# Will this change to a Trainium2 kernel pass its check?

The kernel runs 3 model parts in a row (gemma, jetmoe, whisper) on the 8 cores of one Trainium2 chip. It is written with Tile and Bass and kept as a source tree under src/, which a build step joins into one file. The check builds it, runs it in the instruction-level simulator with the race detector on, and compares the outputs with a reference. The source before the change passes.

## The change

~~~diff
--- /dev/null
+++ b/src/common/pipeline.py
@@ -0,0 +1,42 @@
+from src.common.kernel import ALU
+from src.common.order import mm
+def held(tiles):
+    return [getattr(t, "tile", t) for t in tiles]
+class Semaphores:
+    def __init__(self, tc, name, sets):
+        self.sets = [[tc.alloc_semaphore(f"{name}{n}{part}") for part in ("a", "b", "act", "out")] for n in range(sets)]
+        self.turns = 0
+    def next(self):
+        n, use = self.turns % len(self.sets), self.turns // len(self.sets) + 1
+        self.turns += 1
+        return (*self.sets[n], use)
+def group(k, out, pairs, sem):
+    pairs = list(pairs)
+    for n, (lhsT, rhs) in enumerate(pairs):
+        last = k.nc.tensor.matmul(out, lhsT, rhs, start=n == 0, stop=n == len(pairs) - 1)
+    last.then_inc(sem, 1)
+    return len(pairs)
+def gated(k, sems, gate, up, func, act, out, tiles, one_bank=False):
+    nc = k.nc
+    a, b, acted, done, use = sems.next()
+    with k.tc.tile_critical(name="gated", done={(done, 1): held(tiles)}):
+        n = group(k, *gate, a) + group(k, *up, b)
+        nc.scalar.wait_ge(b if one_bank else a, use)
+        nc.scalar.activation(act, gate[0], func).then_inc(acted, 1)
+        nc.vector.wait_ge(acted, use)
+        nc.vector.wait_ge(b, use)
+        nc.vector.tensor_tensor(out, act, up[0], ALU.mult).then_inc(done, 1)
+    yield mm(n, gate[0].shape[-1])
+def copied(k, sems, ps, pairs, out, tiles):
+    nc = k.nc
+    a, _, _, done, use = sems.next()
+    with k.tc.tile_critical(name="copied", done={(done, 1): held(tiles)}):
+        n = group(k, ps, pairs, a)
+        if sems.turns % 2:
+            nc.scalar.wait_ge(a, use)
+            nc.scalar.copy(out, ps).then_inc(done, 1)
+        else:
+            nc.vector.wait_ge(a, use)
+            nc.vector.tensor_copy(out, ps).then_inc(done, 1)
+    yield mm(n, ps.shape[-1])
+
--- a/src/common/stream.py
+++ b/src/common/stream.py
@@ -1,41 +1,58 @@
 from src.common.arena import width
 SEMAPHORES = 12
 PACKET = 13000
+class Place:
+    def __init__(self, name, shape, dtype, sources):
+        self.name, self.shape, self.dtype, self.sources = name, shape, dtype, sources
+        self.tile, self.span, self.released = None, None, False
+    def __getitem__(self, index):
+        assert self.tile is not None, f"{self.name} is used before the ring has room for it"
+        return self.tile[index]
 class Stream:
     def __init__(self, tc, arena, span):
         self.tc, self.nc, self.arena = tc, tc.nc, arena
         self.base, self.size = arena.spans[span]
         self.cursor, self.turn = 0, 0
+        self.waiting, self.live = [], []
         self.sems = [tc.alloc_semaphore(f"stream{n}") for n in range(SEMAPHORES)]
     def room(self, name, shape, dtype):
-        t = self._next(name, shape, dtype)
-        self.nc.vector.memset(t[0:1, 0, 0:1], 0.0)
-        return t
-    def _take(self, shape, dtype):
-        need = width(dtype)
-        for n in shape[1:]:
-            need *= n
-        need = (need + 63) // 64 * 64
-        if self.cursor + need > self.size:
-            self.cursor = 0
-        self.cursor += need
-        return self.base + self.cursor - need
-    def _next(self, name, shape, dtype):
-        return self.arena.raw(name, shape, dtype, self._take(shape, dtype))
+        return self.load(name, shape, dtype)
     def load(self, name, shape, dtype, *sources):
-        t = self._next(name, shape, dtype)
+        place = Place(name, shape, dtype, sources)
+        self.waiting.append(place)
+        return place
+    def release(self, *places):
+        for p in places:
+            p.released = True
+        self.live = [p for p in self.live if not p.released]
+        self.go_on()
+    def go_on(self):
+        while self.waiting:
+            place = self.waiting[0]
+            need = width(place.dtype)
+            for n in place.shape[1:]:
+                need *= n
+            need = (need + 63) // 64 * 64
+            at = self.cursor if self.cursor + need <= self.size else 0
+            if any(at < p.span[1] and p.span[0] < at + need for p in self.live):
+                return
+            self.cursor = at + need
+            place.span = (at, at + need)
+            place.tile = self.arena.raw(place.name, place.shape, place.dtype, self.base + at)
+            self.live.append(self.waiting.pop(0))
+            if place.sources:
+                self._start(place)
+    def _start(self, place):
+        t, done, n = place.tile, {}, 0
         sem = self.sems[self.turn % len(self.sems)]
         self.turn += 1
-        done = {}
         with self.tc.tile_critical(name="stream", done=done):
-            n = 0
-            for s in sources:
-                out, in_ = (s[0](t), s[1]) if isinstance(s, tuple) else (t[: shape[0]], s)
-                for a, b in self._pieces(in_, dtype):
+            for s in place.sources:
+                out, in_ = (s[0](t), s[1]) if isinstance(s, tuple) else (t[: place.shape[0]], s)
+                for a, b in self._pieces(in_, place.dtype):
                     self.nc.sync.dma_start(out=out[:, a:b], in_=in_[:, a:b]).then_inc(sem, 16)
                     n += 1
             done[(sem, 16 * n)] = [t]
-        return t
     @staticmethod
     def _pieces(source, dtype):
         rows = source.shape[1]
--- a/src/gemma/ffn.py
+++ b/src/gemma/ffn.py
@@ -1,15 +1,18 @@
 from src.common.arena import BF16, F32
-from src.common.kernel import ACT, ALU
-from src.common.order import mm
+from src.common.kernel import ACT
+from src.common.pipeline import copied, gated
 from src.common.rows import moving
 from src.gemma.config import D, FT, KT, TOK
 CHUNK = 384
-def to_rows(k, innerT, weight, i, send, columns):
+def to_rows(k, sems, innerT, weight, i, send, columns, last=False):
     for n in range(columns.start, columns.stop, CHUNK):
         ps = k.acc([128, CHUNK])
         blocks = [weight(f, n) for f in range(innerT.shape[1])]
-        yield from k.steps(ps[:], ((innerT[:, f, i * 128 : (i + 1) * 128], w) for f, w in enumerate(blocks)), CHUNK, 9)
-        k.evac(send[:, n - columns.start : n - columns.start + CHUNK], ps[:])
+        pairs = [(innerT[:, f, i * 128 : (i + 1) * 128], w) for f, (w, _) in enumerate(blocks)]
+        tiles = [innerT, ps, send, blocks[0][1]]
+        yield from copied(k, sems, ps[:], pairs, send[:, n - columns.start : n - columns.start + CHUNK], tiles)
+        if last:
+            k.stream.release(blocks[0][1])
 def load_hidden(k):
     blocks = []
     for b in range(3):
@@ -22,19 +25,14 @@
 def load_down(k):
     src = k.ins["gemma_w_down"].rearrange("(f p) d -> p f d", p=128)
     blocks = [k.stream.load("g_down", [128, FT, CHUNK], BF16, src[:, :, n : n + CHUNK]) for n in range(0, D, CHUNK)]
-    return lambda f, n: blocks[n // CHUNK][:, f, :]
-def hidden(k, hT, blocks, fs, tiles, hid):
-    nc, n = k.nc, 128 * len(tiles)
+    return lambda f, n: (blocks[n // CHUNK][:, f, :], blocks[n // CHUNK])
+def hidden(k, sems, hT, blocks, fs, tiles, hid):
+    n = 128 * len(tiles)
     at = slice(tiles.start * 128, tiles.stop * 128)
     for f in fs:
         b, j = divmod(f, 3)
-        cut = slice(j * 128, j * 128 + 128)
-        banks = []
-        for w in blocks[b]:
-            ps = k.acc([128, TOK])
-            yield from k.steps(ps[:, 0:n], ((w[:, kt, cut], moving(hT, kt, tiles)) for kt in range(KT)), n)
-            banks.append(ps)
+        g, u = k.acc([128, TOK]), k.acc([128, TOK])
+        product = [(ps[:, 0:n], [(w[:, kt, j * 128 : j * 128 + 128], moving(hT, kt, tiles)) for kt in range(KT)]) for ps, w in zip((g, u), blocks[b])]
         t = k.place("g_gelu", [128, TOK], F32, at=2048 * (f % 2))
-        nc.scalar.activation(t[:, 0:n], banks[0][:, 0:n], ACT.Gelu_apprx_tanh)
-        nc.vector.tensor_tensor(hid[:, f, at], t[:, 0:n], banks[1][:, 0:n], ALU.mult)
+        yield from gated(k, sems, *product, ACT.Gelu_apprx_tanh, t[:, 0:n], hid[:, f, at], [hT, *blocks[b], g, u, t, hid])
 
--- a/src/gemma/layer.py
+++ b/src/gemma/layer.py
@@ -1,5 +1,6 @@
 from src.common.arena import BF16
 from src.common.order import Event
+from src.common.pipeline import Semaphores
 from src.gemma import attention, ffn, front, qkv, stages
 from src.gemma.config import BLOCKS, D, FT, KT, TT
 SCATTERED, GATHERED = 8000, 6000
@@ -14,6 +15,7 @@
         self.send = [k.place("send", [128, D], BF16, at=4608 * (i % 2)) for i in range(8)]
         self.recv = [k.place("recv", [128, D], BF16, at=4608 * (i % 4)) for i in range(8)]
         self.hT = k.place("g_hT", [128, TT, 8, 288], BF16)
+        self.copies = Semaphores(k.tc, "copy", 3)
         self.ready = [Event() for _ in range(TT)]
         self.done = [Event() for _ in range(TT)]
     def load(self):
@@ -44,12 +46,13 @@
         def rows_out(i):
             attention.mix(k, p[i], self.v, f.rs, i, self.mixT)
             yield 1000
-            yield from ffn.to_rows(k, self.mixT, lambda f, n: self.wo[:, f, n : n + ffn.CHUNK], i, self.send[i], range(D))
+            yield from ffn.to_rows(k, self.copies, self.mixT, lambda f, n: (self.wo[:, f, n : n + ffn.CHUNK], self.wo), i, self.send[i], range(D))
             landed = round1.scatter(self.recv[i][:], self.send[i][:])
             k.line.spawn(self.middle(i, landed, round1), rank=1, delay=SCATTERED)
         for i in (0, 1):
             f.squares(i)
             yield from f.transpose(i, self.cols)
+            k.stream.release(f.x[i])
         f.scales(0)
         for i in (0, 1):
             yield from qkv.values(k, self.wv, f.xT[0], i, self.v)
@@ -58,21 +61,25 @@
         for i in (2, 3):
             f.squares(i)
             yield from f.transpose(i, self.cols)
+            k.stream.release(f.x[i])
         p.update(attention.weights(k, self.qT, self.kT, self.mask, (0, 1)))
         yield 600
         for i in (2, 3):
             yield from qkv.values(k, self.wv, f.xT[1], i, self.v)
+        k.stream.release(self.wv)
         f.scales(1)
         yield from rows_out(0)
         yield from rows_out(1)
         yield from qkv.fill(k, self.tabs, f.rs, 1)
         yield from group(1)
+        k.stream.release(self.wk, self.wq, *f.xT)
         yield from meanwhile(range(0, 4))
         p.update(attention.weights(k, self.qT, self.kT, self.mask, (2, 3)))
         yield 1200
         yield from meanwhile(range(4, 10))
         yield from rows_out(2)
         yield from rows_out(3)
+        k.stream.release(self.wo)
     def middle(self, i, landed, round1):
         k = self.k
         landed()
@@ -83,17 +90,18 @@
         arrivals[0]()
         k.line.fire(self.ready[i], 0)
     def inner(self):
-        args = (self.k, self.hT, self.blocks)
+        args = (self.k, self.k.gates, self.hT, self.blocks)
         yield self.ready[1]
         yield from ffn.hidden(*args, range(0, 3), range(0, 2), self.hid)
         yield self.ready[3]
-        yield from ffn.hidden(*args, range(0, 3), range(2, 4), self.hid)
-        yield from ffn.hidden(*args, range(3, FT), range(0, 4), self.hid)
+        for b in range(FT // 3):
+            yield from ffn.hidden(*args, range(3 * b, 3 * b + 3), range(0 if b else 2, 4), self.hid)
+            self.k.stream.release(*self.blocks[b])
     def outer(self, round2, after, last):
         k = self.k
         for i in range(TT):
             send, recv = self.send[4 + i], self.recv[4 + i]
-            yield from ffn.to_rows(k, self.hid, self.down, i, send, range(D))
+            yield from ffn.to_rows(k, self.copies, self.hid, self.down, i, send, range(D), i == TT - 1)
             landed = round2.scatter(recv[:], send[:])
             if i == TT - 1:
                 last()
--- a/src/jetmoe/experts.py
+++ b/src/jetmoe/experts.py
@@ -1,6 +1,7 @@
 from src.common.arena import BF16, F32
-from src.common.kernel import ACT, ALU
+from src.common.kernel import ACT
 from src.common.order import mm
+from src.common.pipeline import gated
 from src.jetmoe.config import BLOCK, CAP, D, FT, INNER, KT, SLOT_TILES
 def load(k):
     gate_up, down = [], []
@@ -15,16 +16,14 @@
         down.append(k.stream.load("m_down", [128, FT, w], BF16, src))
     return [gate_up[n : n + 2] for n in range(0, len(gate_up), 2)], down
 def hidden(k, hgT, blocks, hid, fs):
-    nc = k.nc
     for f in fs:
         b, at = divmod(f, 3)
         ps = k.acc([128, 2, CAP])
-        for n, w in enumerate(blocks[b]):
-            k.matmuls(ps[:, n, :], ((w[:, kt, at * 128 : at * 128 + 128], hgT[:, kt, :]) for kt in range(KT)))
+        product = [(ps[:, n, :], [(w[:, kt, at * 128 : at * 128 + 128], hgT[:, kt, :]) for kt in range(KT)]) for n, w in enumerate(blocks[b])]
         t = k.place("m_act", [128, CAP], F32, at=640 * (f % 2))
-        nc.scalar.activation(t[:], ps[:, 0, :], ACT.Silu)
-        nc.vector.tensor_tensor(hid[:, f, :], t[:], ps[:, 1, :], ALU.mult)
-        yield mm(2 * KT, CAP)
+        yield from gated(k, k.gates, *product, ACT.Silu, t[:], hid[:, f, :], [hgT, *blocks[b], ps, t, hid], one_bank=True)
+        if at == 2 or f == FT - 1:
+            k.stream.release(*blocks[b])
 def shrink(k, hid, down, yT, y):
     nc = k.nc
     for n in range(KT):
@@ -33,6 +32,8 @@
         k.matmuls(ps[:], ((down[b][:, f, at * 128 : at * 128 + 128], hid[:, f, :]) for f in range(FT)))
         k.evac(yT[:, n, :], ps[:])
         yield mm(FT, CAP)
+        if at == 2 or n == KT - 1:
+            k.stream.release(down[b])
         if n % 4 == 1 and n > 4:
             yield from rows(k, yT, y, n - 5)
     yield 0, 400
--- a/src/jetmoe/layer.py
+++ b/src/jetmoe/layer.py
@@ -55,6 +55,7 @@
             if hs is not None:
                 yield from shared.back(k, hs, i - 1, self.hsT)
             hs = yield from shared.product(k, turned[i], i, self.w, self.slots)
+        k.stream.release(self.w)
         k.line.fire(self.shared, 0)
         yield 0, 1000
         yield from shared.back(k, hs, TT - 1, self.hsT)
--- a/src/schedule.py
+++ b/src/schedule.py
@@ -3,6 +3,7 @@
 from src.common.arena import BF16
 from src.common.kernel import ACT, Kernel
 from src.common.order import Event, Timeline
+from src.common.pipeline import Semaphores
 from src.gemma.config import WIDTH
 from src.gemma.layer import Gemma
 from src.jetmoe.gates import Slots
@@ -15,27 +16,29 @@
     with ExitStack() as stack:
         k = Kernel(tc, stack, sbuf_map(), ins, outs)
         k.line = Timeline()
+        k.gates = Semaphores(tc, "gate", 2)
         gemma, whisper = Gemma(k), Whisper(k)
         gemma.load_vectors()
         gemma.load()
         whisper.memory.load()
+        gemma.load_ffn()
+        moe = JetMoe(k, gemma)
+        moe.load()
+        whisper.load()
+        k.stream.go_on()
         gemma.rows.load()
         slots = Slots(k)
         whisper.load_vectors()
-        gemma.load_ffn()
+        landing = [Landing(k, f"y{n}") for n in range(2)]
         zero = k.place("c_zero", [128, WIDTH], BF16)
         k.nc.vector.memset(zero[:], 0.0)
-        landing = [Landing(k, f"y{n}") for n in range(2)]
-        for one in landing:
-            one.clear(zero)
-        moe = JetMoe(k, gemma)
-        moe.load()
-        whisper.load()
         rounds = k.exchange
         def main():
             gemma.prepare()
             yield from gemma.attend(rounds.open([*gemma.recv[0:4], gemma.hT], 8), whisper.memory.turn)
             yield from whisper.remember(gemma.cols[:, 54:57])
+            for one in landing:
+                one.clear(zero)
             k.line.spawn(slots.make(k), rank=4)
             moe.slots = slots
             whisper.prepare()
@@ -47,15 +50,15 @@
             yield from moe.main(lambda: rounds.open([*moe.recv, whisper.h_all[0]], 5))
             k.preload(ACT.Sqrt)
             yield moe.finished[0]
-            yield from whisper.main(rounds.current, moe.y1[0:64, 0, :], last_round, opened, crossing)
+            yield from whisper.main(rounds.current, moe.y1[0:64, 0, :], last_round, opened, collect)
         opened = Event()
         def last_round():
             yield moe.finished[3]
             rounds.open([*whisper.buffers, *(one.rows for one in landing)], SENDS + 2)
             k.line.fire(opened, 0)
-        def crossing():
-            for n, rows in enumerate((gemma.rows.y0, moe.y1)):
-                k.line.spawn(landing[n].collect(rounds.current, rows, outs[n]), rank=4, delay=6000 * n)
+            collect(0)
+        def collect(n):
+            k.line.spawn(landing[n].collect(rounds.current, (gemma.rows.y0, moe.y1)[n], outs[n]), rank=4)
         k.line.spawn(main(), rank=5)
         with tc.manual_schedule(engines={E.PE, E.Pool, E.Activation, E.DVE}):
             k.line.run()
--- a/src/whisper/layer.py
+++ b/src/whisper/layer.py
@@ -46,7 +46,7 @@
         ps = steps.summed(k, self.recv[n], columns)
         k.nc.vector.tensor_tensor(new, ps, new, ALU.add)
         yield 1500
-    def main(self, exchange, y1, last_round, opened, crossing):
+    def main(self, exchange, y1, last_round, opened, collect):
         k, c = self.k, self.cols
         nc = k.nc
         mask = selfattn.mask(k)
@@ -63,11 +63,11 @@
         part = steps.product(k, selfattn.pairs(k, k.mixT, self.wo), 640)
         yield from self.scattered(exchange, 0, part, 640, xs[0], self.bias["b_o"], xs[1])
         yield from self.gathered(exchange, 1, xs[1], st[1], c["g_c"], c["b_c"], ACT.Exp)
-        crossing()
         yield from cross.attend(k, k.hT, self.wcq, c, self.memory.kT, self.memory.v, exchange, self.every)
         part = steps.product(k, selfattn.pairs(k, k.mixT, self.wco), D)
         yield from self.scattered(exchange, 1, part, D, xs[1], self.bias["b_co"], xs[2])
         yield from self.gathered(exchange, 2, xs[2], st[2], c["g_m"], c["b_m"], ACT.Gelu_apprx_tanh)
+        collect(1)
         hid = ffn.hidden(k, k.hT, self.up, c["b_up"])
         part = steps.product(k, ffn.pairs(hid, self.down), D)
         yield from self.scattered(exchange, 2, part, D, xs[2], self.bias["b_down"], xs[3])
--- a/src/whisper/memory.py
+++ b/src/whisper/memory.py
@@ -22,6 +22,8 @@
                 k.nc.tensor.transpose(ps[:, j, :], self.mem[:, j, kt * 128 : kt * 128 + 128], k.consts.ident[:])
             k.evac(self.memT[:, kt, :], ps[:].rearrange("p j t -> p (j t)"))
             yield mm(RT, 128)
+        if tiles.stop == KT:
+            k.stream.release(self.mem)
     def keys(self, bias):
         k = self.k
         for m, (at, n) in enumerate(TILES):
@@ -30,6 +32,7 @@
                 k.matmuls(ps[0:n, :], ((self.w[0][:, kt, at : at + n], self.memT[:, kt, c : c + 384]) for kt in range(KT)))
                 k.nc.vector.tensor_scalar(self.kT[0:n, m, c : c + 384], ps[0:n, :], bias[0:n, m : m + 1], None, ALU.add)
                 yield mm(KT, 384)
+        k.stream.release(self.w[0])
     def values(self):
         k = self.k
         for f in range(RT):
@@ -37,4 +40,5 @@
             k.matmuls(ps[:], ((self.memT[:, kt, f * 128 : f * 128 + 128], self.w[1][:, kt, :]) for kt in range(KT)))
             k.nc.vector.tensor_tensor(self.v[:, f, :], ps[:], self.bias[:], ALU.add)
             yield mm(KT, MINE)
+        k.stream.release(self.w[1], self.memT)
 
~~~

## Review

The diff replaces the stream ring's unconditional placement with waiting places, some of which their users release explicitly. The first hazard is a place that is never released or is read before it is placed. Which lines in src/ touch the stream, its room and its load, and in which files do they lie?

~~~text
$ grep -rnE 'stream|Stream|\.room\(|arena\.raw|spans|def raw' src
src/jetmoe/experts.py:11:            gate_up.append(k.stream.load(f"m_{name}", [128, KT, w], BF16, src))
src/jetmoe/experts.py:15:        down.append(k.stream.load("m_down", [128, FT, w], BF16, src))
src/jetmoe/shared.py:8:    return k.stream.load("s_gu", [128, KT, 2, SHARED], BF16, *w)
src/jetmoe/shared.py:10:    return k.stream.load("s_sd", [128, D], BF16, k.ins["jetmoe_w_sd"][0:128, :])
src/whisper/selfattn.py:7:    w = {n: k.stream.load(f"w_{n}", [128, KT, MINE], BF16, k.ins[f"whisper_w_{n}"].rearrange("(k p) f -> p k f", p=128)) for n in "qkv"}
src/whisper/selfattn.py:9:    o = k.stream.load(
src/whisper/cross.py:7:    q = k.stream.load("w_cq", [128, KT, MINE], BF16, k.ins["whisper_w_cq"].rearrange("(k p) f -> p k f", p=128))
src/whisper/cross.py:9:    o = k.stream.load(
src/whisper/memory.py:12:        k, s = self.k, self.k.stream
src/whisper/memory.py:15:        self.memT = s.room("memT", [128, KT, FRAMES], BF16)
src/whisper/ffn.py:5:    up = k.stream.load("w_up", [128, KT, HIDDEN], BF16, k.ins["whisper_w_up"].rearrange("(k p) f -> p k f", p=128))
src/whisper/ffn.py:6:    down = k.stream.load("w_down", [128, FT, D], BF16, k.ins["whisper_w_down"].rearrange("(f p) d -> p f d", p=128))
src/gemma/layer.py:20:        k, s = self.k, self.k.stream
src/gemma/layer.py:28:        self.front.room()
src/gemma/front.py:13:        self.x.append(self.k.stream.load("x", [128, D], BF16, self.k.ins["gemma_x"][i * 128 : (i + 1) * 128, :]))
src/gemma/front.py:15:        self.xT = [self.k.stream.room("xT", [128, KT, 256], BF16) for _ in range(2)]
src/gemma/ffn.py:19:            pair.append(k.stream.load(f"g_{name}", [128, KT, 384], BF16, src))
src/gemma/ffn.py:24:    blocks = [k.stream.load("g_down", [128, FT, CHUNK], BF16, src[:, :, n : n + CHUNK]) for n in range(0, D, CHUNK)]
src/common/arena.py:12:    def __init__(self, tc, stack, spans):
src/common/arena.py:13:        self.tc, self.spans = tc, spans
src/common/arena.py:19:        offset, size = self.spans[name]
src/common/arena.py:26:    def raw(self, name, shape, dtype, offset):
src/common/stream.py:4:class Stream:
src/common/stream.py:7:        self.base, self.size = arena.spans[span]
src/common/stream.py:9:        self.sems = [tc.alloc_semaphore(f"stream{n}") for n in range(SEMAPHORES)]
src/common/stream.py:24:        return self.arena.raw(name, shape, dtype, self._take(shape, dtype))
src/common/stream.py:30:        with self.tc.tile_critical(name="stream", done=done):
src/common/kernel.py:7:from src.common.stream import Stream
src/common/kernel.py:14:    def __init__(self, tc, stack, spans, ins, outs):
src/common/kernel.py:16:        self.arena = Arena(tc, stack, spans)
src/common/kernel.py:17:        self.stream = Stream(tc, self.arena, "ring")
src/plan.py:23:def stack(spans, base, items):
src/plan.py:25:        spans[name] = (base, size)
~~~

The grep listed the ring's users: jetmoe/experts.py, jetmoe/shared.py, whisper/selfattn.py, cross.py, memory.py, ffn.py, gemma/layer.py, front.py and ffn.py. The diff adds releases in gemma/layer.py, where line 20 takes the stream. In which order are the Gemma places queued, and at which step does each release fall relative to its last reader?

~~~text
$ cat -n src/gemma/layer.py | sed -n '1,80p'
1	from src.common.arena import BF16
2	from src.common.order import Event
3	from src.gemma import attention, ffn, front, qkv, stages
4	from src.gemma.config import BLOCKS, D, FT, KT, TT
5	SCATTERED, GATHERED = 8000, 6000
6	class Gemma:
7	    def __init__(self, k):
8	        self.k = k
9	        self.front, self.rows = front.Front(k), stages.Rows(k)
10	        self.qT, self.kT = (k.place(n, [128, 2, 512], BF16) for n in ("g_qT", "g_kT"))
11	        self.v = k.place("g_v", [128, TT, 256], BF16)
12	        self.mixT = k.place("g_mixT", [128, 2, 512], BF16)
13	        self.hid = k.place("g_hid", [128, FT, 512], BF16)
14	        self.send = [k.place("send", [128, D], BF16, at=4608 * (i % 2)) for i in range(8)]
15	        self.recv = [k.place("recv", [128, D], BF16, at=4608 * (i % 4)) for i in range(8)]
16	        self.hT = k.place("g_hT", [128, TT, 8, 288], BF16)
17	        self.ready = [Event() for _ in range(TT)]
18	        self.done = [Event() for _ in range(TT)]
19	    def load(self):
20	        k, s = self.k, self.k.stream
21	        w = lambda n: s.load(f"g_{n}", [128, KT, 256], BF16, k.ins[f"gemma_w_{n}"].rearrange("(k p) f -> p k f", p=128))
22	        self.front.load(0)
23	        self.front.load(1)
24	        self.wv = w("v")
25	        self.wk, self.wq = w("k"), w("q")
26	        self.front.load(2)
27	        self.front.load(3)
28	        self.front.room()
29	        self.wo = s.load("g_o", [128, 2, D], BF16, k.ins["gemma_w_o"].rearrange("(k p) d -> p k d", p=128))
30	    def load_vectors(self):
31	        self.gains = front.gains(self.k)
32	        self.tabs = qkv.tables(self.k)
33	    def prepare(self):
34	        self.cols = front.columns(self.k, self.gains)
35	        self.mask = attention.mask(self.k)
36	    def load_ffn(self):
37	        self.blocks, self.down = ffn.load_hidden(self.k), ffn.load_down(self.k)
38	    def attend(self, round1, meanwhile):
39	        k, f = self.k, self.front
40	        p = {}
41	        def group(g):
42	            for w, out in ((self.wk, self.kT), (self.wq, self.qT)):
43	                yield from qkv.rotated(k, w, f.xT[g], self.tabs, g, out)
44	        def rows_out(i):
45	            attention.mix(k, p[i], self.v, f.rs, i, self.mixT)
46	            yield 1000
47	            yield from ffn.to_rows(k, self.mixT, lambda f, n: self.wo[:, f, n : n + ffn.CHUNK], i, self.send[i], range(D))
48	            landed = round1.scatter(self.recv[i][:], self.send[i][:])
49	            k.line.spawn(self.middle(i, landed, round1), rank=1, delay=SCATTERED)
50	        for i in (0, 1):
51	            f.squares(i)
52	            yield from f.transpose(i, self.cols)
53	        f.scales(0)
54	        for i in (0, 1):
55	            yield from qkv.values(k, self.wv, f.xT[0], i, self.v)
56	        yield from qkv.fill(k, self.tabs, f.rs, 0)
57	        yield from group(0)
58	        for i in (2, 3):
59	            f.squares(i)
60	            yield from f.transpose(i, self.cols)
61	        p.update(attention.weights(k, self.qT, self.kT, self.mask, (0, 1)))
62	        yield 600
63	        for i in (2, 3):
64	            yield from qkv.values(k, self.wv, f.xT[1], i, self.v)
65	        f.scales(1)
66	        yield from rows_out(0)
67	        yield from rows_out(1)
68	        yield from qkv.fill(k, self.tabs, f.rs, 1)
69	        yield from group(1)
70	        yield from meanwhile(range(0, 4))
71	        p.update(attention.weights(k, self.qT, self.kT, self.mask, (2, 3)))
72	        yield 1200
73	        yield from meanwhile(range(4, 10))
74	        yield from rows_out(2)
75	        yield from rows_out(3)
76	    def middle(self, i, landed, round1):
77	        k = self.k
78	        landed()
79	        arrivals = []
80	        send = lambda shard: arrivals.append(round1.gather(self.hT[:, i], shard))
~~~

Gemma queues x0, x1, wv, wk, wq, x2, x3, then the rooms and wo; lines 58 to 60 read x2 and x3 last, as the patched releases require. The hazards are ring bytes whose overlap depends on raw, the memset dropped from room, the order of semaphore use, and places not yet present at first use. What does arena.raw, called in stream.py, give as ordering between overlapping tiles?

~~~text
$ cat -n src/common/arena.py | sed -n '1,60p'
1	import concourse.bass as bass
2	from concourse import mybir
3	F32 = mybir.dt.float32
4	BF16 = mybir.dt.bfloat16
5	I32 = mybir.dt.int32
6	KB = 1024
7	SBUF_BYTES = 206 * KB
8	BANK = 2 * KB
9	def width(dtype):
10	    return 2 if dtype == BF16 else 4
11	class Arena:
12	    def __init__(self, tc, stack, spans):
13	        self.tc, self.spans = tc, spans
14	        self.pool = stack.enter_context(tc.tile_pool(name="arena", bufs=1))
15	        self.banks = stack.enter_context(tc.tile_pool(name="banks", bufs=1, space=bass.MemoryType.PSUM))
16	        self.turn = {}
17	        self.count = 0
18	    def place(self, name, shape, dtype, at=0):
19	        offset, size = self.spans[name]
20	        need = width(dtype)
21	        for n in shape[1:]:
22	            need *= n
23	        assert at + need <= size, f"{name}: {at} + {need} > {size}"
24	        assert offset + size <= SBUF_BYTES, f"{name} ends at {offset + size}"
25	        return self.raw(name, shape, dtype, offset + at)
26	    def raw(self, name, shape, dtype, offset):
27	        self.count += 1
28	        full = [128, *shape[1:]]
29	        t = self.pool.tile(full, dtype, name=f"{name}_{self.count}", offset=offset)
30	        return t
31	    def bank(self, ring, shape, dtype=F32):
32	        i = self.turn.get(ring, 0)
33	        self.turn[ring] = i + 1
34	        self.count += 1
35	        return self.banks.tile([128, *shape[1:]], dtype, name=f"ps{self.count}", offset=ring[i % len(ring)] * BANK)
~~~

The first grep pointed to plan.py lines 23 to 25, where spans get their base and size, and to kernel.py line 17, which names the span "ring". Whether a place finds room depends on that size. How large is the ring, and which other spans lie beside it?

~~~text
$ cat -n src/plan.py | sed -n '1,60p'
1	from src.common.arena import KB, SBUF_BYTES
2	CONSTS = (
3	    ("c_ramp", 1024), ("c_row", 32), ("c_table", 32), ("c_zero", 768), ("c_ident", 256), ("c_ident32", 512), ("c_fold", 480), ("c_fold0", 480), ("c_fold1", 480),
4	    ("c_same", 512), ("vec_cols", 256), ("w_rows", 256), ("w_cols", 384), ("w_bv", 640), ("w_bias", 2304),
5	)
6	ROWS = (
7	    ("g_own", 3072), ("g_x1", 6144), ("g_y0", 3072), ("g_gain", 1536), ("g_row", 256), ("g_h", 1536), ("g_shard", 1152), ("row_junk", 768), ("row_sum", 1536),
8	    ("g_stat", 32),
9	)
10	SLOTS = (("m_small", 512), ("m_pick", 1280), ("m_scaled", 1280), ("m_back", 1024), ("m_hsT0", 1024), ("m_hsT1", 1024))
11	ATTENTION = (
12	    ("g_qT", 2048), ("g_kT", 2048), ("g_v", 2048), ("g_mixT", 2048), ("cosT", 2048), ("sinT", 2048), ("cos_in", 1024), ("sin_in", 1024),
13	    ("g_rot", 4096), ("g_th", 3072), ("g_p", 3072), ("g_pT", 1536), ("g_cs", 1024), ("g_soft", 128),
14	)
15	FFN = (("g_hid", 9216), ("g_gelu", 4096), ("gap", 8320), ("m_tri", 512), ("m_hs", 832), ("m_silu", 1408))
16	EXPERT = (("m_hgT", 5120), ("m_hidT", 7040), ("m_y", 8192), ("m_act", 1280), ("w_x", 4608))
17	OVERFLOW = (("o_act", 512), ("o_hid", 256), ("o_pos", 32))
18	WHISPER = (
19	    ("w_hT", 1920), ("w_qT", 576), ("w_kT", 576), ("w_v", 640), ("w_sc", 1920), ("w_p", 4608), ("w_pT", 2304), ("w_mix", 640),
20	    ("w_mixT", 576), ("w_part", 2560), ("w_hid", 960), ("w_small", 512), ("w_st", 64), ("w_tail", 192), ("w_mask", 384),
21	)
22	TRAFFIC = (("w_h", 2 * 3072), ("w_recv", 3 * 2560), ("w_every", 512))
23	def stack(spans, base, items):
24	    for name, size in items:
25	        spans[name] = (base, size)
26	        base += (size + 31) // 32 * 32
27	    return base
28	def sbuf_map():
29	    s = {}
30	    at = 0
31	    for items in (CONSTS, ROWS, SLOTS, (("w_ckT", 4608), ("w_cv", 3840), ("send", 9216), ("recv", 18432))):
32	        at = stack(s, at, items)
33	    regions = (
34	        ((("g_hT", 18432),), (("m_h_all", 18432),), (("m_recv", 16384),), TRAFFIC),
35	        (ATTENTION, FFN, EXPERT, WHISPER, (("c_tmp", 1024), ("c_tmp2", 32))),
36	    )
37	    for region in regions:
38	        at = max(stack(s, at, items) for items in region)
39	    s["c_mask"] = (s["m_hsT0"][0], 1536)
40	    s["vec_rows"] = (s["send"][0], 256)
41	    s["w_h0"] = (s["g_x1"][0], 3072)
42	    stack(s, s["w_x"][0], OVERFLOW)
43	    stack(s, stack(s, s["send"][0], (("m_send", 16384),)), (("o_w", 8192), ("o_pick", 3072)))
44	    stack(s, s["m_y"][0], (("o_down", 4096), ("o_hgT", 4096)))
45	    s["m_hT"], s["m_yT"] = (s["m_y"][0], 8192), (s["m_hgT"][0], 5120)
46	    s["g_junk"] = (s["send"][0] + 4608, 4608)
47	    s["ring"] = (at, (SBUF_BYTES - at) // 64 * 64)
48	    return s
~~~

Arena.raw makes one pool tile at a fixed offset, so ordering between overlapping tiles rests with the pool. From plan.py the ring begins at 8416+19104+6144+36096+18432+27264 = 115456 and spans 210944-115456 = 95488 bytes. The diff releases mem, w[0], w[1] and memT in whisper/memory.py. Which pieces does memory queue, in which order, and which methods read memT?

~~~text
$ cat -n src/whisper/memory.py | sed -n '1,45p'
1	from src.common.arena import BF16
2	from src.common.kernel import ALU
3	from src.common.order import mm
4	from src.whisper.config import D, FRAMES, KT, MINE, RT, TILES
5	class Memory:
6	    def __init__(self, k):
7	        self.k = k
8	        self.kT = k.place("w_ckT", [128, 3, FRAMES], BF16)
9	        self.v = k.place("w_cv", [128, RT, MINE], BF16)
10	        self.bias = k.place("w_bv", [128, MINE], BF16)
11	    def load(self):
12	        k, s = self.k, self.k.stream
13	        self.mem = s.load("mem", [128, RT, D], BF16, k.ins["whisper_mem"].rearrange("(f p) d -> p f d", p=128))
14	        self.w = [s.load(f"w_{n}", [128, KT, MINE], BF16, k.ins[f"whisper_w_{n}"].rearrange("(k p) f -> p k f", p=128)) for n in ("ck", "cv")]
15	        self.memT = s.room("memT", [128, KT, FRAMES], BF16)
16	        k.nc.scalar.dma_start(out=self.bias[:], in_=k.ins["whisper_b_cv"][0:MINE].partition_broadcast(128))
17	    def turn(self, tiles):
18	        k = self.k
19	        for kt in tiles:
20	            ps = k.tr([128, RT, 128])
21	            for j in range(RT):
22	                k.nc.tensor.transpose(ps[:, j, :], self.mem[:, j, kt * 128 : kt * 128 + 128], k.consts.ident[:])
23	            k.evac(self.memT[:, kt, :], ps[:].rearrange("p j t -> p (j t)"))
24	            yield mm(RT, 128)
25	    def keys(self, bias):
26	        k = self.k
27	        for m, (at, n) in enumerate(TILES):
28	            for c in range(0, FRAMES, 384):
29	                ps = k.acc([128, 384])
30	                k.matmuls(ps[0:n, :], ((self.w[0][:, kt, at : at + n], self.memT[:, kt, c : c + 384]) for kt in range(KT)))
31	                k.nc.vector.tensor_scalar(self.kT[0:n, m, c : c + 384], ps[0:n, :], bias[0:n, m : m + 1], None, ALU.add)
32	                yield mm(KT, 384)
33	    def values(self):
34	        k = self.k
35	        for f in range(RT):
36	            ps = k.acc([128, MINE])
37	            k.matmuls(ps[:], ((self.memT[:, kt, f * 128 : f * 128 + 128], self.w[1][:, kt, :]) for kt in range(KT)))
38	            k.nc.vector.tensor_tensor(self.v[:, f, :], ps[:], self.bias[:], ALU.add)
39	            yield mm(KT, MINE)
~~~

memory.load queues mem, ck, cv, memT after wo. With plan-derived widths the first pieces fill 73728+15360+6400 = 95488 bytes exactly, so cv returns to offset 0 and waits for x0 and x1, and memT at 6400 to 21760 waits for wv and wk. turn reads mem and writes memT after line 69 of gemma/layer.py. Which coroutines run in schedule.py, changed by the diff, and when does inner start against remember?

~~~text
$ cat -n src/schedule.py | sed -n '1,66p'
1	from contextlib import ExitStack
2	from concourse import mybir
3	from src.common.arena import BF16
4	from src.common.kernel import ACT, Kernel
5	from src.common.order import Event, Timeline
6	from src.gemma.config import WIDTH
7	from src.gemma.layer import Gemma
8	from src.jetmoe.gates import Slots
9	from src.jetmoe.layer import JetMoe
10	from src.outputs import Landing
11	from src.plan import sbuf_map
12	from src.whisper.layer import SENDS, Whisper
13	E = mybir.EngineType
14	def run(tc, ins, outs):
15	    with ExitStack() as stack:
16	        k = Kernel(tc, stack, sbuf_map(), ins, outs)
17	        k.line = Timeline()
18	        gemma, whisper = Gemma(k), Whisper(k)
19	        gemma.load_vectors()
20	        gemma.load()
21	        whisper.memory.load()
22	        gemma.rows.load()
23	        slots = Slots(k)
24	        whisper.load_vectors()
25	        gemma.load_ffn()
26	        zero = k.place("c_zero", [128, WIDTH], BF16)
27	        k.nc.vector.memset(zero[:], 0.0)
28	        landing = [Landing(k, f"y{n}") for n in range(2)]
29	        for one in landing:
30	            one.clear(zero)
31	        moe = JetMoe(k, gemma)
32	        moe.load()
33	        whisper.load()
34	        rounds = k.exchange
35	        def main():
36	            gemma.prepare()
37	            yield from gemma.attend(rounds.open([*gemma.recv[0:4], gemma.hT], 8), whisper.memory.turn)
38	            yield from whisper.remember(gemma.cols[:, 54:57])
39	            k.line.spawn(slots.make(k), rank=4)
40	            moe.slots = slots
41	            whisper.prepare()
42	            yield from gemma.inner()
43	            second = rounds.open([*gemma.recv[4:8], moe.h_all], 8)
44	            k.line.spawn(moe.share(), rank=4)
45	            yield from gemma.outer(second, moe.take_over(second), moe.hush)
46	            k.keep_warm(5)
47	            yield from moe.main(lambda: rounds.open([*moe.recv, whisper.h_all[0]], 5))
48	            k.preload(ACT.Sqrt)
49	            yield moe.finished[0]
50	            yield from whisper.main(rounds.current, moe.y1[0:64, 0, :], last_round, opened, crossing)
51	        opened = Event()
52	        def last_round():
53	            yield moe.finished[3]
54	            rounds.open([*whisper.buffers, *(one.rows for one in landing)], SENDS + 2)
55	            k.line.fire(opened, 0)
56	        def crossing():
57	            for n, rows in enumerate((gemma.rows.y0, moe.y1)):
58	                k.line.spawn(landing[n].collect(rounds.current, rows, outs[n]), rank=4, delay=6000 * n)
59	        k.line.spawn(main(), rank=5)
60	        with tc.manual_schedule(engines={E.PE, E.Pool, E.Activation, E.DVE}):
61	            k.line.run()
62	            rounds.close()
63	        print(f"PE timeline: {k.line.now / 1e3:.0f} us, waiting {k.line.stalls / 1e3:.0f} us")
~~~

The hunk of jetmoe/layer.py releases w after the shared product. Ring order after Gemma's down blocks depends on what moe.load queues and on which pieces each JetMoe step reads or releases. In which order are these pieces queued, and is there any piece without a release?

~~~text
$ cat -n src/jetmoe/layer.py | sed -n '1,80p'
1	from src.common import rows
2	from src.common.arena import BF16
3	from src.common.kernel import ALU
4	from src.common.order import Event
5	from src.jetmoe import combine, dispatch, experts, overflow, shared
6	from src.jetmoe.config import BLOCKS, CAP, CUTS, D, EPS, FT, KT, PARTS, TT, WIDTH
7	SCATTERED, GATHERED = 8000, 6000
8	BRANCH = 12
9	class JetMoe:
10	    def __init__(self, k, gemma):
11	        self.k, self.gemma = k, gemma
12	        self.h_all = k.place("m_h_all", [128, TT, 2304], BF16)
13	        self.send = [k.place("m_send", [128, D], BF16, at=4096 * i) for i in range(TT)]
14	        self.recv = [k.place("m_recv", [128, D], BF16, at=4096 * i) for i in range(TT)]
15	        self.hsT = [k.place(f"m_hsT{m}", [128, 512], BF16) for m in range(2)]
16	        self.y1 = k.place("g_own", [PARTS, TT, WIDTH], BF16)
17	        self.ready = [Event() for _ in range(TT)]
18	        self.finished = [Event() for _ in range(TT)]
19	        self.shared, self.returned, self.quiet = Event(), Event(), False
20	    @property
21	    def gain(self):
22	        return self.gemma.cols[:, 36:54]
23	    def load(self):
24	        k = self.k
25	        self.w = shared.load(k)
26	        self.blocks, self.down = experts.load(k)
27	        self.sd = shared.load_down(k)
28	    def hush(self):
29	        self.quiet = True
30	    def take_over(self, round2):
31	        k, g = self.k, self.gemma
32	        def stage(i, landed, recv):
33	            landed()
34	            yield from g.rows.last(i, recv)
35	            x = g.rows.y0[0:PARTS, i, :]
36	            h = k.place("g_h", [128, WIDTH], BF16, at=768 * (i % 2))
37	            yield from rows.rms(k, h[0:PARTS, :], x, g.rows.st[4 + i], CUTS, D, EPS)
38	            arrived = round2.gather_rows(self.h_all[:, i, :], h[0:PARTS, :], BLOCKS)
39	            self.quiet = self.quiet and i < TT - 1
40	            yield 100, GATHERED
41	            arrived()
42	            k.line.fire(self.ready[i], 0)
43	        return stage
44	    def share(self):
45	        k, turned, hs = self.k, {}, None
46	        def turn(i):
47	            yield self.ready[i]
48	            while self.quiet:
49	                yield 0, 400
50	            turned[i] = yield from shared.turned(k, self.h_all, i, self.gain)
51	        yield from turn(0)
52	        for i in range(TT):
53	            if i + 1 < TT:
54	                yield from turn(i + 1)
55	            if hs is not None:
56	                yield from shared.back(k, hs, i - 1, self.hsT)
57	            hs = yield from shared.product(k, turned[i], i, self.w, self.slots)
58	        k.line.fire(self.shared, 0)
59	        yield 0, 1000
60	        yield from shared.back(k, hs, TT - 1, self.hsT)
61	        k.line.fire(self.returned, 0)
62	    def main(self, round3):
63	        k = self.k
64	        hgT = k.place("m_hgT", [128, KT, CAP], BF16)
65	        hid = k.place("m_hidT", [128, FT, CAP], BF16)
66	        yT = k.place("m_yT", [128, KT, CAP], BF16)
67	        y = [k.place("m_y", [128, D], BF16, at=4096 * m) for m in range(2)]
68	        yield self.shared
69	        yield from dispatch.taken(k, self.h_all, self.slots, self.gain, hgT)
70	        yield self.returned
71	        for send in self.send:
72	            k.nc.gpsimd.memset(send[:], 0.0)
73	        yield from experts.hidden(k, hgT, self.blocks, hid, range(0, BRANCH))
74	        overflow.add(k, self.slots, self.h_all, self.gain, self.send)
75	        shared.load_rest(k, y[1])
76	        exchange = round3()
77	        yield from experts.hidden(k, hgT, self.blocks, hid, range(BRANCH, FT))
78	        yield from experts.shrink(k, hid, self.down, yT, y)
79	        for i in range(TT):
80	            yield from combine.tile(k, i, self.slots, y, self.hsT, self.sd, self.send[i])
~~~

main in schedule.py runs attend, remember, inner and outer in sequence, and moe.load queues s_gu, expert blocks and sd, with sd never released in the lines shown. In copied, three sets and an alternating engine let one set's done be incremented by Activation in one use and DVE in the next. The diff puts these in tile_critical with done. Where do the docs define what done and entry wait for?

~~~text
$ grep -rnE 'tile_critical|class .*Critical|critical.*done|done.*critical' docs
(library or docs, not printed)
~~~

The grep pointed to 02-tile.md, where lines 118 to 140 describe the critical section and its done mapping. Two points: whether a done semaphore may be incremented from two engines in different sections, and what an engine has to wait for before it enters a section. What do those paragraphs say of entry waits and of the done counts?

~~~text
$ cat -n docs/trainium-docs/programming-models/02-tile.md | sed -n '84,163p'
(library or docs, not printed)
~~~

The page showed that a listed semaphore's increment waits for the previous section's count, which closes the mixed Activation and DVE increments of done; with done, an instruction of the body is also held until previous work on the tensors that it accesses is over. The counts of a, b and act are not listed, so PE might increment one again before its earlier wait. What duties does the list after line 163 leave to the kernel, in particular for unlisted semaphores?

~~~text
$ cat -n docs/trainium-docs/programming-models/02-tile.md | sed -n '164,204p'
(library or docs, not printed)
~~~

The list left the resetting of unlisted semaphores and body order to the kernel; a, b and act are never cleared in the hunks and use cumulative counts. Open are early releases of x, xT and memT, and the ring tail with sd unreleased. Which lines across src/ read x, xT and memory's keys and values, and which sizes and PSUM banks are set?

~~~text
$ grep -rnE '(self|f)\.x\b|\bxT\b|memory\.|\.(keys|values)\(|def acc|\.bank\(|"w_c?o"|^[A-Z][A-Z_, ]* = .*[0-9]' src
src/jetmoe/config.py:2:D = 2048
src/jetmoe/config.py:3:KT = D // 128
src/jetmoe/config.py:4:TT = 4
src/jetmoe/config.py:5:INNER = 2816
src/jetmoe/config.py:6:FT = INNER // 128
src/jetmoe/config.py:7:SHARED = 176
src/jetmoe/config.py:8:TOKENS = 512
src/jetmoe/config.py:9:CAP = 160
src/jetmoe/config.py:10:REST = CAP - 128
src/jetmoe/config.py:11:BOTH = REST + SHARED - 128
src/jetmoe/config.py:12:BLOCK = 384
src/jetmoe/config.py:13:SLOT_TILES = ((0, 128), (128, REST))
src/jetmoe/config.py:14:EPS = 1e-5
src/jetmoe/config.py:15:CUTS = [(PARTS, 0, 128), (PARTS - 16, 128, WIDTH)]
src/jetmoe/layer.py:7:SCATTERED, GATHERED = 8000, 6000
src/jetmoe/layer.py:8:BRANCH = 12
src/jetmoe/overflow.py:4:PASS = 128
src/whisper/selfattn.py:5:HIDE = -1e6
src/whisper/selfattn.py:10:        "w_o", [128, 3, 640], BF16, (lambda t: t[:, 0:2, :], src[0:256, :].rearrange("(m p) d -> p m d", p=128)),
src/whisper/cross.py:10:        "w_co", [128, 3, D], BF16, (lambda t: t[:, 0:2, :], src[0:256, :].rearrange("(m p) d -> p m d", p=128)),
src/whisper/cross.py:23:        halves = [k.arena.bank((0, 1, 2, 4), [128, 384], F32) for _ in range(2)]
src/whisper/cross.py:35:    op = k.arena.bank((3,), [128, MINE], F32)
src/whisper/config.py:1:D = 1280
src/whisper/config.py:2:KT = D // 128
src/whisper/config.py:3:TOK = 96
src/whisper/config.py:4:HEADS = 5
src/whisper/config.py:5:MINE = HEADS * 64
src/whisper/config.py:6:FRAMES = 768
src/whisper/config.py:7:RT = FRAMES // 128
src/whisper/config.py:8:HIDDEN = 640
src/whisper/config.py:9:FT = HIDDEN // 128
src/whisper/config.py:10:EPS = 1e-5
src/whisper/config.py:11:SCALE = 0.125
src/whisper/config.py:12:TILES = ((0, 128), (128, 128), (256, 64))
src/whisper/config.py:13:CHUNK = 320
src/whisper/config.py:14:BLOCKS, WIDTH = 4, 384
src/whisper/config.py:15:PARTS = BLOCKS * 16
src/whisper/config.py:16:CUTS = ((PARTS, 0, 128), (PARTS - 16, 128, WIDTH))
src/whisper/layer.py:6:SCATTERED, GATHERED, SENDS = 5000, 5000, 7
src/whisper/layer.py:10:        self.memory = memory.Memory(k)
(96 lines in all)
~~~

The output stopped at 40 of 96 lines: JetMoe and Whisper sizes appeared, but the x, xT, keys and values readers, Gemma's constants and acc's banks did not, so those points stay open. The remaining hunk moves Landing.clear behind remember and splits crossing into collect(0) and collect(1). Which memory and engine do clear and collect use, and what orders the clear before remote writes?

~~~text
$ cat -n src/outputs.py | sed -n '1,60p'
1	from src.common.arena import BF16
2	from src.gemma.config import BLOCKS, D, PARTS, WIDTH
3	class Landing:
4	    def __init__(self, k, name):
5	        self.k = k
6	        self.rows = k.nc.dram_tensor(name, [512, D], BF16)
7	    def clear(self, zero):
8	        wide = zero[:].unsqueeze(1).broadcast_to([128, BLOCKS, WIDTH])
9	        for i in range(4):
10	            at = self.rows[i * 128 : (i + 1) * 128, :].rearrange("p (b n) -> p b n", b=BLOCKS)
11	            self.k.nc.sync.dma_start(out=at, in_=wide)
12	    def place_of(self, rank):
13	        return self.rows[:, :].rearrange("(i r a) (b n) -> r b a i n", r=8, a=16, b=BLOCKS)[rank]
14	    def collect(self, exchange, mine, out):
15	        k = self.k
16	        own = self.place_of(0)
17	        for b in range(BLOCKS):
18	            k.nc.sync.dma_start(out=own[b], in_=mine[b * 16 : b * 16 + 16])
19	        exchange.to_first(self.place_of, mine[0:PARTS], self.rows[:, :])
20	        k.nc.sync.dma_start(out=out[:, :], in_=self.rows[:, 0 : out.shape[1]])
21	        yield 0
~~~

outputs.py showed clear and collect starting sync DMAs on DRAM rows; no line read shows what orders the clear before remote writes, though rounds.open lists those rows later. Still open: readers of x, xT, keys and values in unread files, acc's bank ring, the semaphore limit, and the rows handshake.

## Verdict

1. The change turns ring loads into queued places, adds releases, puts matmul groups in sections with done, and moves the landing work.
2. Before, stream.py placed pieces at once and the pool tiles at fixed offsets carried the waits. Now go_on also refuses bytes of live places.
3. The ring is 95488 bytes. Taking Gemma's KT as 18, pieces up to ck end exactly there. cv takes 0 to 6400 after x1's release; memT takes 6400 to 21760 after wv, wk and wq, before turn (layer.py line 70) writes it.
4. The second Gemma block's up half waits for wo and mem. The third's gate half, 77056 to 90880, waits for ck (89088 to 95488), so memT is not overwritten before keys ends, whichever of keys and values comes first. main runs inner after remember. Expert pieces are likely used in queue order.
5. done of a copy set alternates between Activation and DVE, but 02-tile.md line 157 makes a listed semaphore's increment wait for the previous section's count. a, b and act each come from one engine with cumulative values; before done, gated waits for b and act (and for a without one_bank), and copied waits for a.
6. Open: front.py and qkv.py readers after release, acc's banks, the semaphore limit, and the rounds.open handshake that likely orders clear (outputs.py line 11) before remote writes. The heaviest risk is a place used before it has room; the ring arithmetic shows none.

Forecast: passes.

## The check

~~~text
tile_stack_gemma_jetmoe_whisper.py: 36 modules, 1631 lines
Relative error of output 0 in the simulator: 6.394e-03
Relative error of output 1 in the simulator: 7.468e-03
Relative error of output 2 in the simulator: 9.029e-03
1 passed
~~~

## What the pass rests on

The check passed with errors 6.394e-03, 7.468e-03 and 9.029e-03. In gated, DVE reads the up product after waits on acted and b; without one_bank, Activation waits for the a count, so acted alone says nothing of the up group. Which lines now call gated, and which pass one_bank, so that the reach of the b wait is known?

~~~text
$ grep -rnE 'gated\(|one_bank|wait_ge\(b|wait_ge\(acted|def acc|def group|group\(k' src
src/jetmoe/experts.py:24:        yield from gated(k, k.gates, *product, ACT.Silu, t[:], hid[:, f, :], [hgT, *blocks[b], ps, t, hid], one_bank=True)
src/gemma/layer.py:43:        def group(g):
src/gemma/ffn.py:37:        yield from gated(k, sems, *product, ACT.Gelu_apprx_tanh, t[:, 0:n], hid[:, f, at], [hT, *blocks[b], g, u, t, hid])
src/common/pipeline.py:13:def group(k, out, pairs, sem):
src/common/pipeline.py:19:def gated(k, sems, gate, up, func, act, out, tiles, one_bank=False):
src/common/pipeline.py:23:        n = group(k, *gate, a) + group(k, *up, b)
src/common/pipeline.py:24:        nc.scalar.wait_ge(b if one_bank else a, use)
src/common/pipeline.py:26:        nc.vector.wait_ge(acted, use)
src/common/pipeline.py:27:        nc.vector.wait_ge(b, use)
src/common/pipeline.py:34:        n = group(k, ps, pairs, a)
src/common/kernel.py:24:    def acc(self, shape, dtype=F32, ring=(0, 1, 2, 3)):
~~~

The grep showed that src/common/pipeline.py line 27 is the b wait of gated, that ffn.py line 37 calls gated without one_bank, that experts.py line 24 sets it, and that acc has four banks by default. Without line 27, acted is the one wait that gated itself puts before Gemma's DVE multiply. Does the race detector report PE's up group against that multiply?

The DVE wait on b in gated keeps the multiply from reading the up bank while PE still accumulates into it. Tile adds no waits between instructions of a section, and for Gemma the Activation waits for a, the gate group, so acted does not cover the up group. PE may still have matmuls of the up group to run when the activation of the gate bank starts. Without the wait the multiply should read partial sums, unordered with PE's later matmuls in the same bank, and the detector should report a data race.

~~~diff
--- a/src/common/pipeline.py
+++ b/src/common/pipeline.py
@@ -24,7 +24,6 @@
         nc.scalar.wait_ge(b if one_bank else a, use)
         nc.scalar.activation(act, gate[0], func).then_inc(acted, 1)
         nc.vector.wait_ge(acted, use)
-        nc.vector.wait_ge(b, use)
         nc.vector.tensor_tensor(out, act, up[0], ALU.mult).then_inc(done, 1)
     yield mm(n, gate[0].shape[-1])
 def copied(k, sems, ps, pairs, out, tiles):
~~~

The build should succeed and the simulated run should stop with RaceCondition between PE's matmul into the up PSUM bank and DVE's tensor_tensor of gated, in Gemma's first hidden blocks, likely on several workers.

~~~text
tile_stack_gemma_jetmoe_whisper.py: 36 modules, 1630 lines
E   concourse.bass_interp.WorkerRaceCondition: Worker process crashed during simulation: 1 (exit code 1), 2 (exit code 1), 3 (exit code 1), 4 (exit code 1), 6 (exit code 1), 7 (exit code 1), 8 (exit code 1)
E   Worker 1 raised bass_rust.PsumBankConflict: PSUM bank conflict (core 0): DVE READ(ps274_1547) and the earlier PE WRITE(ps274_1547) both use PSUM bank 3, partitions 0-31, and nothing orders them: the earlier instruction is PE instruction #1181 and engine DVE is only synchronized with PE instructions through #1164. Two engines may not access one 2048-byte PSUM bank within the same 32-partition quadrant at the same time, reads included and whether or not their bytes overlap (here partitions 0-127 on PE and 0-127 on DVE): the bank is one single-ported RAM per partition and the hardware does not arbitrate. On trn2 the NEFF runs to completion and NRT reports TRAINIUM_NC_ERROR_TYPE_PSUM_COLLISION (NRT_EXEC_COMPLETED_WITH_ERR, code 1004), a colliding read can return corrupted data and a colliding Activation or DVE write is mostly dropped; measured for every pairing of a PE write, an Activation read or write and a DVE read or write in one block, clean across quadrants and across banks. Order the two with a semaphore wait, or put them on different banks. (neuron-cc's scheduler fences such 
E   Prior Instruction I-1585 :  PE Matmult out=[dt.float32@ps274_1547_set:[[512, 128], [1, 256]]] in=[dt.bfloat16@g_hT_49_171_set+176:[[9216, 128], [288, 16], [1, 16]], dt.bfloat16@g_up_183_963_set+6144:[[6912, 128], [1, 128]]] start_tensor_calc=False stop_tensor_calc=False tile_size=(128, 128) tile_position=(0, 0)  layer=timed_kernel
E   Current Instruction I-1590 : DVE TensorTensor wait:S[copy0out]>=8 out=[dt.bfloat16@g_hid_32_154_set:[[4608, 128], [1, 256]]] in=[dt.float32@g_gelu_275_1548_set:[[512, 128], [1, 256]], dt.float32@ps274_1547_set:[[512, 128], [1, 256]]] op=AluOpType.mult  update:S[gate0out]++1 layer=timed_kernel
E   Prior WRITE AP: PhysicalAccessPattern(ap=[[512, 128], [1, 256]], offset=0, dtype=dt.float32, dynamic_ap_info=None, memref='ps274_1547', memsetref='ps274_1547_set', shape_register=None, bass_ap=None)
E   Current READ AP: PhysicalAccessPattern(ap=[[512, 128], [1, 256]], offset=0, dtype=dt.float32, dynamic_ap_info=None, memref='ps274_1547', memsetref='ps274_1547_set', shape_register=None, bass_ap=None)
E   Prior Instruction Traceback:
E     File "test_sim_stack_gemma_jetmoe_whisper.py", line 1161, in test_tile_stack_gemma_jetmoe_whisper
E       _rtest()
E     File "test_sim_stack_gemma_jetmoe_whisper.py", line 867, in test_tile_stack_gemma_jetmoe_whisper
E       _ret = tile_stack_gemma_jetmoe_whisper_kernel(tc, ins, outs)
E     File "src/main.py:8, in tile_stack_gemma_jetmoe_whisper_kernel
E       schedule__run(tc, ins, outs)
E     File "src/schedule.py:64, in schedule__run
E       k.line.run()
E     File "src/common/order.py:30, in run
E       said = next(thread[2])
E     File "src/schedule.py:45, in main
E       yield from gemma.inner()
E     File "src/gemma/layer.py:95, in inner
E       yield from gemma_ffn__hidden(*args, range(0, 3), range(0, 2), self.hid)
E     File "src/gemma/ffn.py:37, in gemma_ffn__hidden
E       yield from common_pipeline__gated(k, sems, *product, common_kernel__ACT.Gelu_apprx_tanh, t[:, 0:n], hid[:, f, at], [hT, *blocks[b], g, u, t, hid])
E     File "src/common/pipeline.py:23, in common_pipeline__gated
E       n = common_pipeline__group(k, *gate, a) + common_pipeline__group(k, *up, b)
E     File "src/common/pipeline.py:16, in common_pipeline__group
E       last = k.nc.tensor.matmul(out, lhsT, rhs, start=n == 0, stop=n == len(pairs) - 1)
E   Current Instruction Traceback:
E     File "test_sim_stack_gemma_jetmoe_whisper.py", line 1161, in test_tile_stack_gemma_jetmoe_whisper
E       _rtest()
E     File "test_sim_stack_gemma_jetmoe_whisper.py", line 867, in test_tile_stack_gemma_jetmoe_whisper
E       _ret = tile_stack_gemma_jetmoe_whisper_kernel(tc, ins, outs)
E     File "src/main.py:8, in tile_stack_gemma_jetmoe_whisper_kernel
E       schedule__run(tc, ins, outs)
E     File "src/schedule.py:64, in schedule__run
E       k.line.run()
E     File "src/common/order.py:30, in run
E       said = next(thread[2])
E     File "src/schedule.py:45, in main
E       yield from gemma.inner()
...
E       yield from common_pipeline__gated(k, sems, *product, common_kernel__ACT.Gelu_apprx_tanh, t[:, 0:n], hid[:, f, at], [hT, *blocks[b], g, u, t, hid])
E     File "src/common/pipeline.py:27, in common_pipeline__gated
E       nc.vector.tensor_tensor(out, act, up[0], common_kernel__ALU.mult).then_inc(done, 1)
E   (The other workers' errors are in this exception's `raised`, and on stderr.)
1 failed
~~~

## Why

In gated (src/common/pipeline.py), PE computes Gemma's gate and up products in two PSUM tiles, and DVE multiplies the activated gate by the up product. Activation waits on a there, so acted does not cover the up group; DVE's wait on b does. By 02-tile.md, Tile puts no waits between the instructions of a tile_critical body. The changed kernel passed with the wait on b. Without it, worker 1 raised PsumBankConflict: nothing ordered DVE's read of ps274_1547 in bank 3 behind PE instruction #1181, a matmul into that tile. The runs do not isolate ring releases, copy sets, landing order or JetMoe's use of gated.

The forecast named RaceCondition; worker 1's report was a PSUM bank conflict.

In these runs Gemma's multiply held when ordered behind the matmuls into its up bank and failed with that order removed.

Read before the verdict: src/gemma/layer.py:1-80, src/common/arena.py:1-60, src/plan.py:1-60, src/whisper/memory.py:1-45, src/schedule.py:1-66, src/jetmoe/layer.py:1-80, docs/trainium-docs/programming-models/02-tile.md:84-163, docs/trainium-docs/programming-models/02-tile.md:164-204, src/outputs.py:1-60.
